# Will this change to a Trainium2 kernel pass its check?

The kernel runs 3 model parts in a row (pythia410, gru, glmedge) on the 8 cores of one Trainium2 chip. It is written with Tile and Bass and kept as a source tree under src/, which a build step joins into one file. The check builds it, runs it in the instruction-level simulator with the race detector on, and compares the outputs with a reference. The source before the change passes.

## The change

~~~diff
--- a/src/pythia410/attend.py
+++ b/src/pythia410/attend.py
@@ -6,7 +6,7 @@
     nc, keys, consts, end = kit.nc, (b + 1) * P, kit.consts, None
     chunks = [(at, min(512, keys - at)) for at in range(0, keys, 512)]
     top = kit.new("p_max", [P, c.HEADS, 3], F32)
-    left = Countdown(kit, ("max", b), c.HEADS * len(chunks))
+    left, ready = Countdown(kit, ("max", b), c.HEADS * len(chunks)), [("qk", j) for j in range(b + 1)]
     def reduce(ps, slots, h, i, after):
         yield Do({"DVE": costs.dve(ps.shape[1])}, after=after)
         nc.vector.tensor_reduce(top[:, h, i : i + 1], ps[:], AXIS.X, ALU.max)
@@ -15,7 +15,7 @@
     for h in range(c.HEADS):
         for i, (at, n) in enumerate(chunks):
             last = at + n == keys
-            piece = yield Do({"PE": costs.pe(n) + last * costs.pe(P)}, until=(("qk", b), "c_masks"), take=("bank",), after=end)
+            piece = yield Do({"PE": costs.pe(n) + last * costs.pe(P)}, until=(*ready, "c_masks"), take=("bank",), after=end)
             ps, q = kit.bank(piece.slots[0], [P, n], F32), st.q[b][0]
             def scores():
                 one = nc.tensor.matmul(ps[:], lhsT=q[:, h, :], rhs=st.k[:, h, at : at + n], start=True, stop=not last)
--- a/src/tuning.py
+++ b/src/tuning.py
@@ -1,10 +1,10 @@
 SLACK = 0.08
-BASE = (-1.0, 10.0, 20.0, 30.0, 40.0, 49.0, 60.0, 70.0, 83.0, 87.0)
-NORMALIZE, QKV, HIDDEN, ATTEND, PARTS, OWN, FINISH = -16.0, 5.0, 18.0, 2.0, 20.0, 15.0, 24.0
+BASE = (-43.0, 16.3, 23.1, 28.0, 44.0, 52.0, 66.0, 66.0, 76.2, 85.0)
+NORMALIZE, QKV, HIDDEN, ATTEND, PARTS, OWN, FINISH = 27.0, 0.0, 36.0, -22.0, 20.0, -20.0, 36.0
 CAUTION, HASTE = 2.0, 0.2
-STEP = -8.0
-UNITS = (29.0, -4.0, 85.0, 12.1)
-GLM = 60.0
-PIECES = 3.0
-TOKENS = 0.0
+STEP = 0.0
+UNITS = (34.5, 5.5, 87.7, 90.1)
+GLM = 43.3
+PIECES = 2.0
+TOKENS = -34.0
 
~~~

## Review

The diff changes the wait of every score piece in maxima of attend.py from one key ("qk", b) to the list ready and retunes src/tuning.py. This read of src/pythia410/attend.py asks what the scores read, which slots they take, and what follows after them in the same function.

~~~text
$ cat -n src/pythia410/attend.py | sed -n '1,75p'
1	from src.common import costs
2	from src.common.types import ACT, ALU, AXIS, BF16, F32, P
3	from src.common.weave import Countdown, Do
4	from src.pythia410 import config as c
5	def maxima(kit, st, b, rank):
6	    nc, keys, consts, end = kit.nc, (b + 1) * P, kit.consts, None
7	    chunks = [(at, min(512, keys - at)) for at in range(0, keys, 512)]
8	    top = kit.new("p_max", [P, c.HEADS, 3], F32)
9	    left = Countdown(kit, ("max", b), c.HEADS * len(chunks))
10	    def reduce(ps, slots, h, i, after):
11	        yield Do({"DVE": costs.dve(ps.shape[1])}, after=after)
12	        nc.vector.tensor_reduce(top[:, h, i : i + 1], ps[:], AXIS.X, ALU.max)
13	        kit.give(*slots)
14	        left.one_done()
15	    for h in range(c.HEADS):
16	        for i, (at, n) in enumerate(chunks):
17	            last = at + n == keys
18	            piece = yield Do({"PE": costs.pe(n) + last * costs.pe(P)}, until=(("qk", b), "c_masks"), take=("bank",), after=end)
19	            ps, q = kit.bank(piece.slots[0], [P, n], F32), st.q[b][0]
20	            def scores():
21	                one = nc.tensor.matmul(ps[:], lhsT=q[:, h, :], rhs=st.k[:, h, at : at + n], start=True, stop=not last)
22	                if last:
23	                    one = nc.tensor.matmul(ps[:, n - P :], lhsT=consts.identity[:], rhs=consts.mask[:], start=False, stop=True)
24	                return one
25	            kit.sections.fill(scores, [q, st.k, ps] + [consts.identity, consts.mask] * last)
26	            kit.spawn(reduce(ps, piece.slots, h, i, piece.end), rank)
27	            end = piece.end
28	    yield Do({"DVE": 0.16}, until=(("max", b),))
29	    low = kit.new("p_negmax", [P, c.HEADS], BF16)
30	    nc.vector.tensor_reduce(low[:], top[:, :, 0 : len(chunks)], AXIS.X, ALU.max, negate=True)
31	    return low
32	def shift(kit, st, b, low):
33	    nc, row = kit.nc, slice(c.HEAD, c.HEAD + 1)
34	    piece = yield Do({"PE": costs.pe(P, 2)}, take=("bank",))
35	    ps = kit.bank(piece.slots[0], [P, c.HEADS, P], F32)
36	    for h in range(c.HEADS):
37	        nc.tensor.matmul(ps[row, h, :], lhsT=low[:, h : h + 1], rhs=kit.consts.identity[:], start=True, stop=True)
38	    last = yield Do(costs.evac(256))
39	    kit.copy(last.engine, st.q[b][0][row, :, :], ps[row, :, :])
40	    kit.give(*piece.slots)
41	def weights(kit, st, b, rank):
42	    nc, consts, (q, q_slot) = kit.nc, kit.consts, st.q[b]
43	    cells = [(j, h) for h in range(c.HEADS) for j in range(b + 1)]
44	    groups = [cells[at : at + 4] for at in range(0, len(cells), 4)]
45	    left, exp, held, end = Countdown(kit, ("exp", b), len(groups)), None, None, None
46	    def power(ps, slots, at, after):
47	        yield Do({"ACT": costs.act(ps.shape[1] * P)}, after=after)
48	        nc.scalar.activation(exp[:, at : at + ps.shape[1], :], ps[:], ACT.Exp, scale=c.SCALE)
49	        kit.give(*slots)
50	        left.one_done()
51	    for g, group in enumerate(groups):
52	        masked = any(j == b for j, _ in group)
53	        piece = yield Do({"PE": costs.pe(P, len(group) + masked)}, take=("bank",) if g else ("bank", "p_exp"), after=end)
54	        if g == 0:
55	            held = piece.slots[1]
56	            exp = kit.new("p_exp", [P, len(cells), P], BF16, held)
57	        ps = kit.bank(piece.slots[0], [P, len(group), P], F32)
58	        def scores():
59	            for i, (j, h) in enumerate(group):
60	                key = st.k[:, h, j * P : (j + 1) * P]
61	                one = nc.tensor.matmul(ps[:, i, :], lhsT=key, rhs=q[:, h, :], start=True, stop=j < b)
62	                if j == b:
63	                    one = nc.tensor.matmul(ps[:, i, :], lhsT=consts.identity[:], rhs=consts.mask_t[:], start=False, stop=True)
64	            return one
65	        kit.sections.fill(scores, [q, st.k, ps] + [consts.identity, consts.mask_t] * masked)
66	        kit.spawn(power(ps, piece.slots[:1], 4 * g, piece.end), rank)
67	        end = piece.end
68	    kit.give(q_slot)
69	    return {cell: exp[:, i, :] for i, cell in enumerate(cells)}, held
70	def attend(kit, st, b, rank):
71	    low = yield from maxima(kit, st, b, rank)
72	    yield from shift(kit, st, b, low)
73	    weight, held = yield from weights(kit, st, b, rank)
74	    yield from mix(kit, st, b, weight)
75	    kit.give(held)
~~~

Lines 15 to 21 show that each score matmul reads st.q[b][0] and columns at to at+n of st.k after a bank slot is taken; line 68 gives q_slot back. From the key ("qk", b) in line 18: where in src/ are such keys signalled, and where are q slots, banks and attend called?

~~~text
$ grep -rnE '"qk"|p_exp|p_max|p_negmax|attend\(|maxima\(|"bank"|st\.q\b|st\.k\b|tuning|TOKENS|PIECES|GLM|UNITS' src
src/gru/config.py:7:UNITS = STEPS // PAIR
src/gru/tail.py:7:from src.tuning import CAUTION, HASTE
src/gru/tail.py:9:    return HASTE if u == c.UNITS - 1 else CAUTION
src/gru/tail.py:18:    piece = yield Do({"PE": costs.pe(P, 9)}, until=(("g_state", c.PAIR * u + 1), "g_out", "g_small"), take=("bank",))
src/gru/tail.py:52:    piece = yield Do({"PE": costs.pe(P, 9 * n)}, until=("g_up", ("g_up", "bias")), take=("bank",))
src/gru/cell.py:5:from src.tuning import HASTE
src/gru/cell.py:9:    piece = yield Do({"PE": costs.pe(c.ROWS, 8)}, until=(key, "g_first"), take=("bank",))
src/gru/loads.py:59:        piece = yield Do({"PE": costs.pe(c.ROWS, 9)}, until=("g_h0", "c_identity"), take=("bank", "bank"))
src/schedule.py:15:from src import tuning as t
src/schedule.py:24:        kit.spawn(attend.attend(kit, st, b, rank + t.ATTEND), rank + t.ATTEND)
src/schedule.py:29:    piece = yield Do({"PE": 4.0}, until=("c_ones",), take=("bank",))
src/schedule.py:43:    for u in range(g.UNITS):
src/schedule.py:44:        rank = t.UNITS[u]
src/schedule.py:49:    st = e_loads.start(kit, t.GLM - t.PIECES)
src/schedule.py:51:    kit.spawn(query.blank(kit, st), t.GLM)
src/schedule.py:53:        kit.spawn(e_attend.flip_keys(kit, st, n), t.GLM)
src/schedule.py:62:        yield from e_output.parts(kit, st, mix_t, x, t.GLM)
src/schedule.py:64:    kit.spawn(front(), t.GLM)
src/schedule.py:78:        keys += [(n, u) for u in range(g.UNITS) for n in ("g_mixed", "g_rows")] + [("g_scatter", u) for u in range(g.UNITS - 1)]
src/common/flip.py:5:    piece = yield Do({"PE": costs.pe(n, 8)}, until=(*until, "c_identity"), after=after, take=("bank", *take))
src/common/norm.py:24:        piece = yield Do({"PE": 0.25}, until=("c_mean",), take=("bank",))
src/common/kit.py:14:        self.weave = Weave({"bank": SHARED, **rings})
src/common/banks.py:9:    def new(self, slot, shape, dtype, name="bank"):
src/common/project.py:10:        take = ("bank", ring) if i == 0 else ("bank",)
src/common/weave.py:2:from src.tuning import SLACK
src/common/consts.py:36:        piece = yield Do({"PE": 0.2}, until=("c_wholes",), take=("bank",))
src/common/consts.py:43:        piece = yield Do({"PE": 0.1}, take=("bank",))
src/common/fold.py:8:    piece = yield Do({"PE": costs.pe(size, tiles)}, until=until, take=("bank",))
src/common/exchange.py:5:from src.tuning import CAUTION
src/memory.py:36:    for u in range(g.UNITS):
src/pythia410/config.py:1:TOKENS = 1280
src/pythia410/output.py:8:from src.tuning import CAUTION, HASTE
src/pythia410/project.py:21:    piece = yield Do({"PE": costs.pe(3 * P, 9)}, until=(("hat_t", b), "qkv", ("qkv", "bias")), take=("bank",))
src/pythia410/project.py:43:    piece = yield Do({"PE": costs.pe(P, 4)}, take=("bank",))
src/pythia410/project.py:49:    st.q[b] = q, slot
src/pythia410/project.py:54:    kit.copy(last.engine, st.k[0 : c.HEAD, :, b * P : (b + 1) * P], ps[:, 2:4, :])
src/pythia410/project.py:56:    kit.post(("qk", b))
src/pythia410/plan.py:23:    "p_max": (24, 4),
src/pythia410/plan.py:24:    "p_negmax": (4, 4),
src/pythia410/plan.py:25:    "p_exp": (5120, 2),
(81 lines in all)
~~~

The list points to src/pythia410/project.py:56, where ("qk", b) is posted right after the copy into st.k columns of tile b, and to line 49 for st.q. This read asks which slots the projection takes, in what order, and what it waits for before writing st.k.

~~~text
$ cat -n src/pythia410/project.py | sed -n '1,60p'
1	from src.common import costs, flip, norm
2	from src.common.types import ALU, BF16, F32, P
3	from src.common.weave import Do, Shared
4	from src.pythia410 import config as c
5	def normalize(kit, st, b):
6	    x = lambda: st.x[b][0][:]
7	    mean, scale = yield from norm.statistics(kit, "p_ln", x, c.EPS, until=(("x", b),))
8	    piece = yield Do({"DVE": costs.dve16(c.WIDTH, 4)}, take=("p_hat",))
9	    hat = kit.new("p_hat", [P, c.WIDTH], BF16, piece.slots[0])
10	    norm.apply(kit, hat[:], x(), mean, scale)
11	    kit.give(st.x.pop(b)[1])
12	    def out(slot):
13	        st.hat_t[b] = Shared(kit, kit.new("p_hat_t", [P, c.TILES, P], BF16, slot), slot, 2)
14	        return st.hat_t[b].tile[:]
15	    yield from flip.rows(kit, out, lambda: hat[:], P, take=("p_hat_t",))
16	    kit.give(piece.slots[0])
17	    kit.post(("hat_t", b))
18	    kit.post(("normal", b))
19	def qkv(kit, st, b):
20	    nc, n = kit.nc, c.TURN
21	    piece = yield Do({"PE": costs.pe(3 * P, 9)}, until=(("hat_t", b), "qkv", ("qkv", "bias")), take=("bank",))
22	    hat_t = st.hat_t[b].tile
23	    acc = kit.bank(piece.slots[0], [P, 3, P], F32)
24	    for j in range(c.TILES):
25	        nc.tensor.matmul(acc[:], lhsT=hat_t[:, j, :], rhs=st.qkv[:, :, j, :], start=j == 0, stop=False)
26	    nc.tensor.matmul(acc[:], lhsT=kit.consts.first[:], rhs=st.bias_qkv[:], start=False, stop=True)
27	    st.hat_t[b].done()
28	    heads = acc[:, 0:2, :].rearrange("p a (h e) -> p (a h) e", h=c.HEADS)
29	    yield Do({"DVE": 4 * 0.16}, until=("turn",))
30	    out = kit.new("p_heads", [P, 4, c.HEAD], BF16)
31	    straight, crossed = (kit.new("p_part", [P, 4, 2 * n], F32) for _ in range(2))
32	    cos, sin = (t[:, b, :, :] for t in st.turn)
33	    both = lambda half: sin[:, None, half, :].to_broadcast([P, 4, n])
34	    flat = cos.rearrange("p a n -> p (a n)")[:, None, :].to_broadcast([P, 4, 2 * n])
35	    nc.vector.tensor_tensor(straight[:], heads[:, :, 0 : 2 * n], flat, ALU.mult)
36	    nc.vector.tensor_tensor(crossed[:, :, 0:n], heads[:, :, n : 2 * n], both(0), ALU.mult)
37	    nc.vector.tensor_tensor(crossed[:, :, n : 2 * n], heads[:, :, 0:n], both(1), ALU.mult)
38	    nc.vector.tensor_tensor(out[:, :, 0 : 2 * n], straight[:], crossed[:], ALU.add)
39	    yield Do({"ACT": costs.act(192) + costs.act(128)}, after=piece.end, until=("p_buffers",))
40	    nc.scalar.copy(out[:, :, 2 * n :], heads[:, :, 2 * n :])
41	    nc.scalar.copy(st.v[:, b, :, 0 : c.HEAD], acc[:, 2, :].rearrange("p (h e) -> p h e", h=c.HEADS))
42	    kit.give(*piece.slots)
43	    piece = yield Do({"PE": costs.pe(P, 4)}, take=("bank",))
44	    ps = kit.bank(piece.slots[0], [c.HEAD, 4, P], BF16)
45	    for s in range(4):
46	        nc.tensor.transpose(ps[:, s, :], out[:, s, :], kit.consts.identity[:])
47	    last = yield Do(costs.evac(256, 16), take=("p_q",))
48	    q, slot = st.queries[last.slots[0].index], last.slots[0]
49	    st.q[b] = q, slot
50	    kit.copy(last.engine, q[0 : c.HEAD, :, :], ps[:, 0:2, :])
51	    yield Do({"DVE": 0.12})
52	    nc.vector.memset(q[c.HEAD : c.HEAD + 1, :, :], 0.0)
53	    last = yield Do(costs.evac(256, 16), after=piece.end)
54	    kit.copy(last.engine, st.k[0 : c.HEAD, :, b * P : (b + 1) * P], ps[:, 2:4, :])
55	    kit.give(*piece.slots)
56	    kit.post(("qk", b))
~~~

The list also points to src/schedule.py:15 to 24, where tuning is imported as t and attend is spawned with rank plus ATTEND. This read asks how the tuning numbers become ranks there and in which order the pipelines are spawned.

~~~text
$ cat -n src/schedule.py | sed -n '1,80p'
1	from src import memory
2	from src.common.kit import Kit
3	from src.common.types import BF16, F32, P
4	from src.common.weave import Do
5	from src.glmedge import attend as e_attend
6	from src.glmedge import config as e
7	from src.glmedge import loads as e_loads
8	from src.glmedge import output as e_output
9	from src.glmedge import query
10	from src.gru import cell, tail
11	from src.gru import config as g
12	from src.gru import loads as g_loads
13	from src.pythia410 import attend, hidden, loads, output, project
14	from src.pythia410 import config as p
15	from src import tuning as t
16	REPORT = True
17	def pythia410(kit):
18	    st = loads.start(kit, 0)
19	    for b in range(p.BLOCKS):
20	        rank = t.BASE[b]
21	        kit.spawn(project.normalize(kit, st, b), rank + t.NORMALIZE)
22	        kit.spawn(project.qkv(kit, st, b), rank + t.QKV)
23	        kit.spawn(hidden.hidden(kit, st, b), rank + t.HIDDEN)
24	        kit.spawn(attend.attend(kit, st, b, rank + t.ATTEND), rank + t.ATTEND)
25	        kit.spawn(output.parts(kit, st, b), rank + t.PARTS)
26	        kit.spawn(output.own_rows(kit, st, b), rank + t.OWN)
27	        kit.spawn(output.finish(kit, st, b), t.STEP if b < g.STEPS else rank + t.FINISH)
28	def warm_up(kit):
29	    piece = yield Do({"PE": 4.0}, until=("c_ones",), take=("bank",))
30	    acc = kit.bank(piece.slots[0], [P, P], F32)
31	    for i in range(60):
32	        kit.nc.tensor.matmul(acc[:], lhsT=kit.consts.ones[:], rhs=kit.consts.ones[:], start=True, stop=True)
33	    yield Do({"ACT": 0.3})
34	    junk = kit.new("p_mix", [P, P], BF16)
35	    kit.nc.scalar.copy(junk[:], acc[:])
36	    kit.give(*piece.slots)
37	def gru(kit):
38	    st = g_loads.start(kit, 1.0)
39	    st.states = kit.states
40	    for i in range(g.STEPS):
41	        kit.spawn(cell.drive(kit, st, i), t.STEP)
42	        kit.spawn(cell.step(kit, st, i), t.STEP)
43	    for u in range(g.UNITS):
44	        rank = t.UNITS[u]
45	        kit.spawn(tail.residual(kit, st, u), rank)
46	        kit.spawn(tail.mixed(kit, st, u), rank)
47	        kit.spawn(tail.mlp(kit, st, u), rank)
48	def glmedge(kit):
49	    st = e_loads.start(kit, t.GLM - t.PIECES)
50	    st.kt = {}
51	    kit.spawn(query.blank(kit, st), t.GLM)
52	    for n in range(e.HALF // 4):
53	        kit.spawn(e_attend.flip_keys(kit, st, n), t.GLM)
54	    x = lambda: kit.exchange.slots["g_final", 0][0][0 : e.SEQS, :]
55	    def front():
56	        yield from query.normalize(kit, st, x, (("g_final", 0), "e_matrices", "e_pick"))
57	        yield from query.project(kit, st)
58	        heads = yield from query.turn(kit, st)
59	        yield from query.place(kit, st, heads)
60	        weight = yield from e_attend.weights(kit, st)
61	        mix_t = yield from e_attend.mix(kit, st, weight)
62	        yield from e_output.parts(kit, st, mix_t, x, t.GLM)
63	        yield from e_output.finish(kit, st)
64	    kit.spawn(front(), t.GLM)
65	def run(tc, ins, outs):
66	    kit = Kit(tc, ins, outs, memory.ROWS, memory.RINGS)
67	    kit.mean_of_pieces, sixteen = kit.new("c_mean", [P, P], F32), kit.new("c_sixteen", [P, 16], BF16)
68	    with kit.exchange.opened(memory.swapped(kit)), tc.manual_schedule():
69	        kit.spawn(kit.consts.stage(), -20.0)
70	        kit.spawn(kit.consts.row_sum("c_wholes", sixteen), 14)
71	        kit.spawn(kit.consts.piece_mean(kit.mean_of_pieces, sixteen), 15)
72	        kit.spawn(kit.find_core(), 0.15)
73	        kit.spawn(warm_up(kit), 0.0)
74	        pythia410(kit)
75	        gru(kit)
76	        glmedge(kit)
77	        keys = [("p_scatter", b) for b in range(p.BLOCKS - 1)] + [("g_state", i) for i in range(g.STEPS)]
78	        keys += [(n, u) for u in range(g.UNITS) for n in ("g_mixed", "g_rows")] + [("g_scatter", u) for u in range(g.UNITS - 1)]
79	        kit.spawn(kit.exchange.settle((*keys, ("p_out", p.BLOCKS - 2)), keys), 99)
80	        end = kit.weave.run()
~~~

schedule.py lines 19 to 27 spawn the pipelines with BASE[b] plus an offset, except that finish takes STEP for b below g.STEPS, and project.py line 47 takes p_q before the post of ("qk", b) in line 56. Reading src/common/weave.py, home of Do and Countdown imported by attend.py: what happens when a task cannot proceed for want of a key or a slot?

~~~text
$ cat -n src/common/weave.py | sed -n '1,80p'
1	from src.common.costs import handoff
2	from src.tuning import SLACK
3	LATE = 1e9
4	class Moment(float):
5	    def __new__(cls, time, engine=None):
6	        self = super().__new__(cls, time)
7	        self.engine = engine
8	        return self
9	START = Moment(0.0)
10	class Do:
11	    def __init__(self, costs, after=None, until=(), take=(), behind=None):
12	        self.costs, self.after, self.until, self.take, self.behind = costs, after, until, take, behind
13	class Piece:
14	    def __init__(self, engine, end, slots, behind):
15	        self.engine, self.end, self.slots, self.behind = engine, end, slots, behind
16	class Slot:
17	    def __init__(self, ring, index):
18	        self.ring, self.index, self.time = ring, index, START
19	class Shared:
20	    def __init__(self, kit, tile, slot, readers):
21	        self.kit, self.tile, self.slot, self.readers = kit, tile, slot, readers
22	    def done(self):
23	        self.readers -= 1
24	        if not self.readers:
25	            self.kit.give(self.slot)
26	class Countdown:
27	    def __init__(self, kit, key, left):
28	        self.kit, self.key, self.left = kit, key, left
29	    def one_done(self):
30	        self.left -= 1
31	        if not self.left:
32	            self.kit.post(self.key)
33	class Task:
34	    def __init__(self, stage, rank, after):
35	        self.stage, self.rank, self.last, self.do = stage, rank, after, None
36	class Weave:
37	    def __init__(self, rings):
38	        self.rings = {name: [Slot(name, i) for i in range(n)] for name, n in rings.items()}
39	        self.free, self.posted, self.tasks, self.now, self.log = {}, {}, [], START, []
40	    def spawn(self, stage, rank, after=START):
41	        self.tasks.append(Task(stage, rank, after))
42	        self._advance(self.tasks[-1], None)
43	    def post(self, key, delay=0.0):
44	        self.posted[key] = Moment(self.now + delay) if delay else self.now
45	    def give(self, *slots):
46	        for slot in slots:
47	            slot.time = self.now
48	            self.rings[slot.ring].append(slot)
49	    def _advance(self, task, value):
50	        try:
51	            task.do = task.stage.send(value)
52	        except StopIteration:
53	            self.tasks.remove(task)
54	    def _start(self, task):
55	        do = task.do
56	        if any(key not in self.posted for key in do.until):
57	            return LATE, "", 0.0
58	        needs = [self.posted[key] for key in do.until] + [task.last if do.after is None else do.after]
59	        for ring in set(do.take):
60	            slots, count = sorted(s.time for s in self.rings[ring]), do.take.count(ring)
61	            if len(slots) < count:
62	                return LATE, "", 0.0
63	            needs.append(slots[count - 1])
64	        starts = []
65	        for engine, us in do.costs.items():
66	            start = max([self.free.get(engine, START)] + [m + handoff(getattr(m, "engine", None), engine) for m in needs])
67	            starts.append((start + us, start, engine, us))
68	        _, start, engine, us = min(starts)
69	        return start, engine, us
70	    def busy(self):
71	        total = {}
72	        for engine, start, end, *_ in self.log:
73	            total[engine] = total.get(engine, 0.0) + end - start
74	        return total
75	    def run(self):
76	        while self.tasks:
77	            starts = [(*self._start(task), i) for i, task in enumerate(self.tasks)]
78	            first = min(starts)[0]
79	            if first >= LATE:
80	                waits = [(t.rank, t.do.costs, [k for k in t.do.until if k not in self.posted], t.do.take) for t in self.tasks]
~~~

The same list shows src/pythia410/plan.py lines 23 to 25 with sizes and counts for p_max, p_negmax and p_exp. This read asks how many slots p_q, p_exp and the other pythia410 tiles have, and which of them are rings handed out through take.

~~~text
$ cat -n src/pythia410/plan.py | sed -n '1,60p'
1	ROWS = {
2	    "p_qkv": (6144, 1),
3	    "p_up": (8192, 1),
4	    "p_out": (2048, 1),
5	    "p_down": (8192, 1),
6	    "p_gains": (16, 4),
7	    "p_bias_qkv": (768, 1),
8	    "p_bias_up": (1024, 1),
9	    "p_bias_sum": (512, 1),
10	    "p_turn": (320, 2),
11	    "p_x": (2048, 2),
12	    "p_hat": (2048, 1),
13	    "p_hat_t": (2048, 2),
14	    "p_ln_stats": (48, 2),
15	    "p_ln_mean": (8, 4),
16	    "p_ln_spread": (4, 4),
17	    "p_ln_scale": (4, 4),
18	    "p_heads": (512, 3),
19	    "p_part": (256, 4),
20	    "p_k": (5120, 1),
21	    "p_q": (512, 3),
22	    "p_v": (2600, 1),
23	    "p_max": (24, 4),
24	    "p_negmax": (4, 4),
25	    "p_exp": (5120, 2),
26	    "p_qkv_raw": (6144, 1, "p_down", 0),
27	    "p_turn_raw": (2048, 2, "p_exp", 0),
28	    "p_recip": (8, 4),
29	    "p_mix": (256, 2),
30	    "p_mix_t": (256, 3),
31	    "p_gelu": (2048, 2),
32	    "p_hid": (1024, 2),
33	    "p_send": (2048, 2),
34	    "p_raw": (1024, 2, "p_send", 0),
35	    "p_bias_part": (256, 2, "p_send", 1),
36	    "p_own_x": (256, 2),
37	    "p_own_xb": (512, 2),
38	    "p_own": (256, 3),
39	    "p_scatter": (2048, 3),
40	    "p_gather": (2048, 10),
41	}
42	RINGS = {name: ROWS[name][1] for name in ("p_x", "p_hat", "p_hat_t", "p_exp", "p_q", "p_mix_t", "p_gelu", "p_hid", "p_send", "p_own_x", "p_own_xb", "p_own")}
~~~

weave.py lines 56 to 69 make a missing key or slot give LATE, and plan.py line 21 gives p_q three slots. Lines 81 onward are unread: how does run choose among ready tasks by rank, and what does it do when every start is LATE?

~~~text
$ cat -n src/common/weave.py | sed -n '75,120p'
75	    def run(self):
76	        while self.tasks:
77	            starts = [(*self._start(task), i) for i, task in enumerate(self.tasks)]
78	            first = min(starts)[0]
79	            if first >= LATE:
80	                waits = [(t.rank, t.do.costs, [k for k in t.do.until if k not in self.posted], t.do.take) for t in self.tasks]
81	                raise RuntimeError(f"nothing can go on: {waits}")
82	            _, start, i, engine, us = min((self.tasks[i].rank, s, i, e, us) for s, e, us, i in starts if s <= first + SLACK)
83	            task, taken = self.tasks[i], []
84	            for ring in task.do.take:
85	                slot = min(self.rings[ring], key=lambda s: (s.time, s.index))
86	                self.rings[ring].remove(slot)
87	                taken.append(slot)
88	            self.now = self.free[engine] = Moment(start + us, engine)
89	            self.log.append((engine, start, self.now, task.rank, task.stage.__name__))
90	            own, other = self.now, None
91	            if task.do.behind:
92	                begins = [(max(self.free.get(e, START), start + late), us, e) for e, (late, us) in task.do.behind.items()]
93	                begin, us, other = min(begins, key=lambda x: x[0] + x[1])
94	                self.now = self.free[other] = Moment(begin + us, other)
95	                self.log.append((other, begin, self.now, task.rank, task.stage.__name__))
96	            task.last = self.now
97	            self._advance(task, Piece(engine, own, taken, other))
98	        return self.now
~~~

plan.py lists p_max with four copies and not among RINGS in line 42, while attend.py line 8 makes it before the first yield and weave.py line 42 advances a task at spawn. Reading src/common/kit.py: to which files do new and sections lead?

~~~text
$ cat -n src/common/kit.py | sed -n '1,80p'
1	from concourse import bass
2	from src.common.arena import Arena
3	from src.common.banks import SHARED, Banks
4	from src.common.consts import Consts
5	from src.common.exchange import Exchange
6	from src.common.section import Sections
7	from src.common.stream import Stream
8	from src.common.weave import Do, Weave
9	class Kit:
10	    def __init__(self, tc, ins, outs, rows, rings):
11	        self.tc, self.nc, self.ins, self.outs = tc, tc.nc, ins, outs
12	        self.pid = None
13	        self.arena, self.banks = Arena(tc, rows), Banks(tc)
14	        self.weave = Weave({"bank": SHARED, **rings})
15	        self.stream, self.exchange, self.consts = Stream(self), Exchange(self), Consts(self)
16	        self.sections = Sections(self)
17	        self.post, self.give, self.spawn = self.weave.post, self.weave.give, self.weave.spawn
18	    def new(self, name, shape, dtype, slot=None):
19	        return self.arena.new(name, shape, dtype, slot if slot is None or isinstance(slot, int) else slot.index)
20	    def bank(self, slot, shape, dtype):
21	        return self.banks.new(slot, shape, dtype)
22	    def find_core(self):
23	        yield Do({"SP": 2.7})
24	        self.pid = self.nc.sync.partition_id()
25	        self.post("pid")
26	    def own(self, base, rows):
27	        return bass.ds(self.pid * rows + base, rows)
28	    def copy(self, engine, out, src):
29	        if engine == "ACT":
30	            return self.nc.scalar.copy(out, src)
31	        return {"DVE": self.nc.vector, "POOL": self.nc.gpsimd}[engine].tensor_copy(out, src)
32	    def close(self):
33	        self.arena.close()
34	        self.banks.close()
~~~

kit.py line 19 hands new to Arena in src/common/arena.py, and weave.py lines 77 to 97 issue the earliest start, with rank breaking near ties. Reading src/common/arena.py: does a new p_max or p_exp release, replace or wait for the earlier tile on the same bytes?

~~~text
$ cat -n src/common/arena.py | sed -n '1,60p'
1	from contextlib import ExitStack
2	from src.common.types import LIMIT, SIZE
3	ALIGN = 32
4	class Arena:
5	    def __init__(self, tc, rows):
6	        self.rows, self.at, self.turn, end = rows, {}, {}, 0
7	        for name, row in rows.items():
8	            size, slots = -(-row[0] // ALIGN) * ALIGN, row[1]
9	            if len(row) == 2:
10	                self.at[name], end = (end, size), end + size * slots
11	            else:
12	                below, first = self.at[row[2]]
13	                self.at[name] = (below + first * row[3], size)
14	                assert self.at[name][0] + size * slots <= end, name
15	        assert end <= LIMIT, f"the plan needs {end} of {LIMIT} bytes"
16	        self.end, self.stack = end, ExitStack()
17	        self.pool = self.stack.enter_context(tc.sbuf_pool(name="arena", bufs=1))
18	    def new(self, name, shape, dtype, slot=None):
19	        at, size = self.at[name]
20	        used = SIZE[dtype]
21	        for n in shape[1:]:
22	            used *= n
23	        assert used <= size, (name, shape, size)
24	        if slot is None:
25	            slot = self.turn.get(name, 0)
26	            self.turn[name] = (slot + 1) % self.rows[name][1]
27	        return self.pool.tile(list(shape), dtype, name=name, offset=at + slot * size)
28	    def close(self):
29	        self.stack.close()
~~~

attend.py line 25 gives q, st.k and the bank tile to kit.sections.fill, and kit.py line 6 names src/common/section.py as its home. This read asks what section.fill waits for and signals, so whether the list of keys changes the semaphore order between the copies into st.k and the score matmuls.

~~~text
$ cat -n src/common/section.py | sed -n '1,60p'
1	RING = 3
2	class Step:
3	    def __init__(self, engine, emit, tiles, after=()):
4	        self.engine, self.emit, self.tiles, self.after = engine, emit, tiles, after
5	class Sections:
6	    def __init__(self, kit):
7	        self.kit, self.turn = kit, 0
8	        self.rings = {e: [kit.tc.alloc_semaphore(f"{e}{i}") for i in range(RING)] for e in ("PE", "ACT", "DVE")}
9	        self.ports = {"PE": kit.nc.tensor, "ACT": kit.nc.scalar, "DVE": kit.nc.vector}
10	    def fill(self, emit, tiles):
11	        self.run([Step("PE", emit, tiles)])
12	    def pair(self, fill, reads, acc, engine, empty, writes):
13	        self.run([Step("PE", fill, [*reads, acc]), Step(engine, empty, [acc, *writes], after=(0,))])
14	    def run(self, steps):
15	        sems = {e: ring[self.turn % RING] for e, ring in self.rings.items()}
16	        self.turn += 1
17	        counts, place, tiles = {}, [], {}
18	        for step in steps:
19	            counts[step.engine] = counts.get(step.engine, 0) + 1
20	            place.append((step.engine, counts[step.engine]))
21	            tiles.setdefault(step.engine, []).extend(t for t in step.tiles if t not in tiles[step.engine])
22	        done = {(sems[e], n): tiles[e] for e, n in counts.items()}
23	        with self.kit.tc.tile_critical(done=done):
24	            for step in steps:
25	                for engine, count in (place[i] for i in step.after):
26	                    if engine != step.engine:
27	                        self.ports[step.engine].wait_ge(sems[engine], count)
28	                step.emit().then_inc(sems[step.engine], 1)
~~~

arena.py line 27 places a tile by offset through pool.tile and writes no wait of its own, and section.py lines 14 to 28 do not use the keys. Hazards open: overlapping bytes after retuned ranks, swapped block order in exchanges, q-slot blocking, p_max reuse. Reading src/memory.py, named by schedule.py lines 66 and 68: what does swapped do?

~~~text
$ cat -n src/memory.py | sed -n '1,60p'
1	from src.common.types import BF16, F32, P
2	from src.glmedge import config as e
3	from src.glmedge import plan as e_plan
4	from src.gru import config as g
5	from src.gru import plan as g_plan
6	from src.pythia410 import config as p
7	from src.pythia410 import plan as p_plan
8	COMMON = {
9	    "c_minus_half": (4, 1),
10	    "f_gain": (32, 3),
11	    "c_ones": (256, 1),
12	    "c_zeros": (256, 1),
13	    "c_identity": (256, 1),
14	    "c_first": (256, 1),
15	    "c_middle": (256, 1),
16	    "c_mask": (256, 1),
17	    "c_mask_t": (256, 1),
18	    "c_total": (512, 2),
19	    "c_wholes": (64, 1),
20	    "c_sixteen": (32, 1),
21	    "c_flipped": (256, 1),
22	    "c_mean": (512, 1),
23	}
24	SCATTERS = p_plan.ROWS["p_scatter"][1]
25	ROWS = {**COMMON, **p_plan.ROWS, **g_plan.ROWS, **e_plan.ROWS}
26	RINGS = {**p_plan.RINGS, **g_plan.RINGS, **e_plan.RINGS}
27	def swapped(kit):
28	    wide = lambda name, slot: kit.new(name, [P, p.WIDTH], BF16, slot)[:]
29	    pieces = lambda name, slot: kit.new(name, [P, 8, P], BF16, slot)[:]
30	    parts = [pieces("p_scatter", i) for i in range(SCATTERS)]
31	    rows = [(("p_scatter", b), parts[b % SCATTERS]) for b in range(p.BLOCKS)]
32	    rows += [(("p_gather", b), wide("p_gather", b)) for b in range(p.BLOCKS)]
33	    states = [kit.new("g_state", [P, g.TILES, g.PAIR, g.ROWS], BF16, i) for i in range(2)]
34	    rows += [(("g_state", i), states[i // 2 % 2][:, :, i % 2, :]) for i in range(g.STEPS)]
35	    twice = {"g_rows": [wide("g_rows", i) for i in range(2)], "g_scatter": [pieces("g_scatter", i) for i in range(2)]}
36	    for u in range(g.UNITS):
37	        rows.append((("g_mixed", u), kit.new("g_mixed", [P, P], F32, u)[:]))
38	        rows += [((n, u), tiles[u % 2]) for n, tiles in twice.items()]
39	        rows.append((("g_final", u), wide("g_final", u)))
40	    swap = kit.new("e_swap", [P, 8, e.SHARE], BF16)
41	    kit.states = states
42	    return rows + [("e_split", swap[0 : e.HALF, :, :]), ("e_final", swap[64 : 64 + e.SEQS, :, :])]
~~~

schedule.py lines 77 to 79 settle the keys of p_scatter and g_scatter, and the earlier list shows src/common/exchange.py importing CAUTION. This read asks whether the exchange relies on a fixed block or unit order in its semaphores and slots, which the new BASE, STEP and UNITS ranks could break.

~~~text
$ cat -n src/common/exchange.py | sed -n '1,80p'
1	from contextlib import contextmanager
2	from src.common import costs
3	from src.common.types import GROUPS, SIZE
4	from src.common.weave import Do
5	from src.tuning import CAUTION
6	class Exchange:
7	    def __init__(self, kit):
8	        self.kit, self.cc, self.slots, self.sent = kit, None, {}, {}
9	    @contextmanager
10	    def opened(self, rows):
11	        outs = list({str(id(tile.tensor)) + str(tile.offset): tile for _, tile in rows}.values())
12	        with self.kit.tc.collective(replica_groups=GROUPS, shared_outs=outs, sems=len(rows)) as cc:
13	            self.cc, self.slots = cc, {key: (t, s) for (key, t), s in zip(rows, cc.sems)}
14	            yield
15	    def _send(self, key, src, after, until, caution, pattern):
16	        tile, sem = self.slots[key]
17	        size = SIZE[tile.dtype]
18	        for n in tile.shape:
19	            size *= n
20	        yield Do({"POOL": costs.SEND}, after=after, until=until)
21	        self.cc.remote_dma_broadcast_einops(tile, src, remote_sem=sem, **pattern)
22	        self.sent[key] = self.cc.last_trigger
23	        self.cc.wait_inc(sem, 16, acquire=[tile])
24	        self.kit.post(key, costs.arrival(size) + caution)
25	    def observe(self, key):
26	        yield Do({"POOL": 0.05}, until=(key,))
27	        pool = self.kit.nc.gpsimd
28	        pool.keepalive_nop([pool.lower_ap(self.slots[key][0])])
29	    def settle(self, until, keys):
30	        yield Do({"SP": 2.5}, until=until)
31	        sync, rows = self.kit.nc.sync, [self.slots[key][0] for key in keys]
32	        sync.keepalive_nop([sync.lower_ap(row) for row in rows])
33	    def read(self, key, *instructions):
34	        for one in instructions:
35	            self.kit.tc.declare_no_dep(one.ins, self.sent[key].ins, reason="the arrivals count the own send")
36	    def scatter(self, key, src, after=None, until=(), caution=CAUTION):
37	        return self._send(key, src, after, until, caution, dict(rearrange="R (S i) f -> S (R i) f"))
38	    def parts(self, key, src, after=None, until=(), caution=CAUTION):
39	        return self._send(key, src, after, until, caution, dict(rearrange="R (S i) (c f) -> S (c i) R f", sizes={"c": 8}))
40	    def gather(self, key, src, after=None, until=(), caution=CAUTION):
41	        pieces = src.rearrange_multi_partition("(c i) f -> c i f", c=8)
42	        return self._send(key, pieces, after, until, caution, dict(repeat="R c i f -> S (R i) (c f)"))
43	    def slices(self, key, src, after=None, until=(), caution=CAUTION):
44	        return self._send(key, src, after, until, caution, dict(repeat="R t f -> S t R f"))
45	    def split(self, key, src, after=None, until=(), caution=CAUTION):
46	        return self._send(key, src, after, until, caution, dict(rearrange="R t (S f) -> S t R f"))
~~~

exchange.py lines 13 and 23 pair each key with its own semaphore, and memory.py line 31 lays p_scatter of b on slot b modulo 3, so blocks 6 and 7 use slots 0 and 1. What guards a scatter of b+3 against a late reader of b was not read and stays open. The open question is whether the retuned emission order passes the check.

## Verdict

1. The change makes each score matmul of attend.py line 18 wait for ("qk", j) of every j up to b, and retunes ranks in tuning.py. weave.py lines 77 to 82 start the earliest task, with rank deciding within SLACK.
2. Before, line 18 waited for ("qk", b) and "c_masks", while line 21 reads keys 0 to (b + 1) * P of st.k. project.py line 54 writes one block and line 56 posts its key. If a later block overtook an earlier one, columns could be read before their copy was emitted. BASE now ties blocks 6 and 7 at 66.0; the added keys close that read for any emission order. project.py line 41 emits the copy into st.v ahead of line 56.
3. Blocking: p_q has three slots (plan.py line 21), taken in project.py line 47 and given in attend.py line 68. A cycle needs three later blocks to hold slots while an earlier block has none. Ranks never fall with b, so this is unlikely, but no line read excludes it.
4. Semaphores: exchange.py line 13 gives each key its own.
5. Memory: p_scatter repeats every three blocks (memory.py line 31), so 6 and 7 do not collide. The guard before reuse by b+3, p_max reuse (attend.py line 8) and Tile's handling of overlapping tiles were not read; they stay open and weigh most, as possible race or deadlock. The likely outcome is still a pass.

Forecast: passes.

## The check

~~~text
tile_stack_pythia410_gru_glmedge.py: 41 modules, 1758 lines
Relative error of output 0 in the simulator: 3.591e-03
Relative error of output 1 in the simulator: 4.843e-03
Relative error of output 2 in the simulator: 6.028e-03
1 passed
~~~

## What the pass rests on

The check passed, with relative errors of 3.591e-03, 4.843e-03 and 6.028e-03, and project.py line 56 posts one key per block. Whether a score without the earlier keys reads unwritten bytes depends on who writes st.k first: which lines of src/pythia410 make p_k, blank it, or post p_buffers?

~~~text
$ grep -rnE 'p_k"|p_buffers|st\.k|p_q"|memset|"x"|TOKENS' src/pythia410
src/pythia410/config.py:1:TOKENS = 1280
src/pythia410/project.py:7:    mean, scale = yield from norm.statistics(kit, "p_ln", x, c.EPS, until=(("x", b),))
src/pythia410/project.py:39:    yield Do({"ACT": costs.act(192) + costs.act(128)}, after=piece.end, until=("p_buffers",))
src/pythia410/project.py:47:    last = yield Do(costs.evac(256, 16), take=("p_q",))
src/pythia410/project.py:52:    nc.vector.memset(q[c.HEAD : c.HEAD + 1, :, :], 0.0)
src/pythia410/project.py:54:    kit.copy(last.engine, st.k[0 : c.HEAD, :, b * P : (b + 1) * P], ps[:, 2:4, :])
src/pythia410/plan.py:20:    "p_k": (5120, 1),
src/pythia410/plan.py:21:    "p_q": (512, 3),
src/pythia410/plan.py:42:RINGS = {name: ROWS[name][1] for name in ("p_x", "p_hat", "p_hat_t", "p_exp", "p_q", "p_mix_t", "p_gelu", "p_hid", "p_send", "p_own_x", "p_own_xb", "p_own")}
src/pythia410/loads.py:7:from src.tuning import BASE, TOKENS
src/pythia410/loads.py:47:        tokens(kit, st, b, BASE[b] - TOKENS)
src/pythia410/loads.py:54:    kit.stream.add(rank, ("x", b), load, queue="ACT", ring="p_x", late=costs.MARGIN if b > 2 else 0.0)
src/pythia410/loads.py:89:    st.k = kit.new("p_k", [P, c.HEADS, c.TOKENS], BF16)
src/pythia410/loads.py:90:    st.queries = [kit.new("p_q", [P, c.HEADS, P], BF16, i) for i in range(plan.RINGS["p_q"])]
src/pythia410/loads.py:95:            nc.gpsimd.memset(q[c.HEAD :, :, :], 0.0)
src/pythia410/loads.py:96:        nc.gpsimd.memset(st.v[:, :, :, c.HEAD : c.HEAD + 1], 0.5)
src/pythia410/loads.py:97:        yield Do({"ACT": costs.act(c.HEADS * c.TOKENS)}, until=("c_middle",))
src/pythia410/loads.py:99:        cells = st.k[low, :, :].rearrange("p h (b t) -> p (h b) t", t=P)
src/pythia410/loads.py:101:        kit.post("p_buffers")
src/pythia410/attend.py:21:                one = nc.tensor.matmul(ps[:], lhsT=q[:, h, :], rhs=st.k[:, h, at : at + n], start=True, stop=not last)
src/pythia410/attend.py:25:            kit.sections.fill(scores, [q, st.k, ps] + [consts.identity, consts.mask] * last)
src/pythia410/attend.py:60:                key = st.k[:, h, j * P : (j + 1) * P]
src/pythia410/attend.py:65:        kit.sections.fill(scores, [q, st.k, ps] + [consts.identity, consts.mask_t] * masked)
~~~

loads.py line 89 makes st.k, line 99 takes st.k[low, :, :] before p_buffers is posted, and line 47 ranks the token loads by BASE[b] less TOKENS. Which partitions of st.k does that write cover, and in which order are the x loads of blocks 6 and 7 added?

~~~text
$ cat -n src/pythia410/loads.py | sed -n '40,103p'
40	    st.down = kit.new("p_down", [P, c.HIDDEN_TILES, c.WIDTH], BF16)
41	    rows = w("w_down").rearrange("(j p) n -> p j n", p=P)
42	    both = [lambda: (st.out, st.out[:, 0, :], w("w_o")), lambda: (st.down, st.down[:], rows)]
43	    stream.add(rank + 0.4, "w_down", *both, until=folded, queue="ACT", piece=2048)
44	    tokens(kit, st, 2, rank + 0.3)
45	    row_biases(kit, st, rank + 0.5)
46	    for b in range(3, c.BLOCKS):
47	        tokens(kit, st, b, BASE[b] - TOKENS)
48	    buffers(kit, st)
49	    return st
50	def tokens(kit, st, b, rank):
51	    def load(slot):
52	        st.x[b] = kit.new("p_x", [P, c.WIDTH], BF16, slot), slot
53	        return st.x[b][0], st.x[b][0][:], kit.ins["pythia410_x"][b * P : (b + 1) * P, :]
54	    kit.stream.add(rank, ("x", b), load, queue="ACT", ring="p_x", late=costs.MARGIN if b > 2 else 0.0)
55	def turn_tables(kit, st, rank):
56	    nc, raw = kit.nc, [kit.new("p_turn_raw", [c.BLOCKS, P, c.TURN], BF16) for _ in range(2)]
57	    names = ("pythia410_cos", "pythia410_sin")
58	    loads = [lambda t=t, n=n: (t, t[:], kit.ins[n][:, :].rearrange("(b p) n -> b p n", p=P)) for t, n in zip(raw, names)]
59	    kit.stream.add(rank, "p_turn_raw", *loads)
60	    st.turn = [kit.new("p_turn", [P, c.BLOCKS, 2, c.TURN], BF16) for _ in range(2)]
61	    def flip():
62	        piece = yield Do({"PE": costs.pe(10, 16)}, until=("p_turn_raw", "c_identity"), take=("bank",))
63	        ps = kit.bank(piece.slots[0], [P, 2, c.TURN, 16], BF16)
64	        for t in range(2):
65	            for i in range(c.TURN):
66	                nc.tensor.transpose(ps[:, t, i, 0 : c.BLOCKS], raw[t][:, :, i], kit.consts.identity[0 : c.BLOCKS, 0 : c.BLOCKS])
67	        yield Do({"DVE": 4 * costs.dve(80)})
68	        for t, signs in enumerate(((1.0, 1.0), (-1.0, 1.0))):
69	            for half, sign in enumerate(signs):
70	                src = ps[:, t, :, 0 : c.BLOCKS].rearrange("p i b -> p b i")
71	                nc.vector.tensor_scalar(st.turn[t][:, :, half, :], src, sign, None, ALU.mult)
72	        kit.give(*piece.slots)
73	        kit.post("turn")
74	    kit.spawn(flip(), rank)
75	def row_biases(kit, st, rank):
76	    parts, loads = [kit.new("p_bias_part", [P, P], BF16) for _ in range(2)], []
77	    for part, name in zip(parts, ("b_o", "b_down")):
78	        src = kit.ins["pythia410_" + name][:].rearrange("(c f) -> c f", f=P)[:, None, :].to_broadcast([8, c.OWN, P])
79	        loads.append(lambda part=part, src=src: (part, part[:], src))
80	    kit.stream.add(rank, "p_bias_parts", *loads)
81	    st.bias_sum = kit.new("p_bias_sum", [P, P], F32)
82	    def add():
83	        yield Do({"POOL": costs.pool(P)}, until=("p_bias_parts",))
84	        kit.nc.gpsimd.tensor_tensor(st.bias_sum[:], parts[0][:], parts[1][:], ALU.add)
85	        kit.post("p_bias_sum")
86	    kit.spawn(add(), rank)
87	def buffers(kit, st):
88	    nc = kit.nc
89	    st.k = kit.new("p_k", [P, c.HEADS, c.TOKENS], BF16)
90	    st.queries = [kit.new("p_q", [P, c.HEADS, P], BF16, i) for i in range(plan.RINGS["p_q"])]
91	    st.v = kit.new("p_v", [P, c.BLOCKS, c.HEADS, c.HEAD + 1], BF16)
92	    def fill():
93	        yield Do({"POOL": 0.7})
94	        for q in st.queries:
95	            nc.gpsimd.memset(q[c.HEAD :, :, :], 0.0)
96	        nc.gpsimd.memset(st.v[:, :, :, c.HEAD : c.HEAD + 1], 0.5)
97	        yield Do({"ACT": costs.act(c.HEADS * c.TOKENS)}, until=("c_middle",))
98	        low, shape = slice(c.HEAD, P), [P - c.HEAD, c.HEADS * c.BLOCKS, P]
99	        cells = st.k[low, :, :].rearrange("p h (b t) -> p (h b) t", t=P)
100	        nc.scalar.copy(cells, kit.consts.middle[low, None, :].to_broadcast(shape))
101	        kit.post("p_buffers")
102	    kit.spawn(fill(), 0)
~~~

loads.py line 54 adds each x load to kit.stream with a rank, ring p_x and a late term for b above 2; kit.py line 7 names src/common/stream.py. This read asks how the stream orders loads of equal or different rank.

~~~text
$ cat -n src/common/stream.py | sed -n '1,60p'
1	from src.common import costs, order
2	from src.common.types import BF16, P
3	from src.common.weave import Do, Moment
4	RING = 12
5	DEPTH = 2
6	PIECE = 1024
7	class Stream:
8	    def __init__(self, kit):
9	        self.kit, self.turn = kit, 0
10	        self.issued, self.ends, self.slots = [], [0.0] * 4, {}
11	        self.ring = [kit.tc.alloc_semaphore(f"load{i}") for i in range(RING)]
12	    def queue(self, name):
13	        return {"SP": self.kit.nc.sync, "ACT": self.kit.nc.scalar}[name]
14	    def store(self, out, src):
15	        self.kit.nc.sync.dma_start(out=out, in_=src)
16	    def load(self, pairs, queue="SP", piece=PIECE):
17	        sem = self.ring[self.turn % RING]
18	        self.turn += 1
19	        with self.kit.tc.tile_critical(done={(sem, 16 * len(pairs)): [tile for tile, _, _ in pairs]}):
20	            for _, out, src in pairs:
21	                self.queue(queue).dma_start(out=out, in_=src, max_dma_last_dim=piece).then_inc(sem, 16)
22	    def stage(self, key, loads, until=(), queue="SP", ring=None, piece=PIECE, late=0.0):
23	        take = (ring,) if ring else ()
24	        issue = costs.ISSUE_OWN if "pid" in until else costs.ISSUE
25	        done = yield Do({queue: issue * len(loads)}, until=until, take=take)
26	        pairs = [load(*done.slots) for load in loads]
27	        self.load(pairs, queue, piece)
28	        size = sum(out.nbytes() if callable(out.nbytes) else out.nbytes for _, out, _ in pairs)
29	        yield Do({"DMA": size / costs.RATE})
30	        self.kit.post(key, costs.LATENCY + late)
31	    def flow(self, pieces, ring=None, until=()):
32	        issue = costs.ISSUE_OWN if "pid" in until else costs.ISSUE
33	        for i, (key, load) in enumerate(pieces):
34	            after = Moment(max(self.ends[-DEPTH], self.ends[-1] - costs.LATENCY))
35	            piece = yield Do({"SP": issue}, until=until if i == 0 else (), after=after, take=(ring,) if ring else ())
36	            tile, out, src = load(*piece.slots)
37	            self.slots[key] = tile, *piece.slots
38	            dma = self.kit.nc.sync.dma_start(out=out, in_=src, max_dma_last_dim=PIECE)
39	            if len(self.issued) >= DEPTH:
40	                order.after(self.kit, dma, self.issued[-DEPTH])
41	            self.issued.append(dma)
42	            size = out.nbytes() if callable(out.nbytes) else out.nbytes
43	            last = yield Do({"DMA": size / costs.RATE})
44	            self.ends.append(last.end + costs.LATENCY)
45	            self.kit.post(key, costs.LATENCY + costs.MARGIN)
46	    def add(self, rank, key, *loads, **how):
47	        self.kit.spawn(self.stage(key, loads, **how), rank)
48	    def wide(self, name, srcs, ktiles, cols):
49	        out = self.kit.new(name, [P, len(srcs), ktiles, cols], BF16)
50	        cut = lambda s: s.rearrange("(p j) n -> p j n", j=ktiles)
51	        return out, [lambda i=i, s=s: (out, out[:, i, :, :], cut(s)) for i, s in enumerate(srcs)]
52	    def deep(self, name, src, ktiles, cols):
53	        out = self.kit.new(name, [P, ktiles, cols], BF16)
54	        return out, [lambda j=j: (out, out[:, j, :], src[j * P : (j + 1) * P, :]) for j in range(ktiles)]
55	    def column(self, name, src, ktiles):
56	        out = self.kit.new(name, [P, ktiles], BF16)
57	        return out, [lambda: (out, out[:], src.rearrange("(p j) -> p j", j=ktiles))]
58	    def row(self, name, srcs, size):
59	        out = self.kit.new(name, [1, len(srcs) * size], BF16)
60	        return out, [lambda i=i, s=s: (out, out[:, i * size : (i + 1) * size], s.unsqueeze(0)) for i, s in enumerate(srcs)]
~~~

loads.py line 99 selects partitions from HEAD upward, so that fill leaves the head rows of st.k to project.py line 54; lines 46 and 47 give blocks 6 and 7 equal load ranks. With the wait on the earlier blocks' keys taken away, does an emission order in which a block's scores precede an earlier block's copy show in the check?

The list ready makes the scores of block b wait for the key copies of all blocks up to b. weave.py line 82 chooses by start time after rank, and BASE gives blocks 6 and 7 the same rank, so block 7 can likely finish its projection before block 6. With ("qk", b) alone, attend.py line 21 is then likely emitted ahead of project.py line 54 for the earlier block, and the PE should read head rows of st.k that loads.py line 100 never fills and that no copy has yet written.

~~~diff
--- a/src/pythia410/attend.py
+++ b/src/pythia410/attend.py
@@ -15,7 +15,7 @@
     for h in range(c.HEADS):
         for i, (at, n) in enumerate(chunks):
             last = at + n == keys
-            piece = yield Do({"PE": costs.pe(n) + last * costs.pe(P)}, until=(*ready, "c_masks"), take=("bank",), after=end)
+            piece = yield Do({"PE": costs.pe(n) + last * costs.pe(P)}, until=(("qk", b), "c_masks"), take=("bank",), after=end)
             ps, q = kit.bank(piece.slots[0], [P, n], F32), st.q[b][0]
             def scores():
                 one = nc.tensor.matmul(ps[:], lhsT=q[:, h, :], rhs=st.k[:, h, at : at + n], start=True, stop=not last)
~~~

Bad read: the simulator likely stops at the score matmul of attend.py line 21, in block 7, because it reads uninitialized bytes of p_k in the columns of block 6.

~~~text
tile_stack_pythia410_gru_glmedge.py: 41 modules, 1758 lines
Relative error of output 0 in the simulator: 3.591e-03
Relative error of output 1 in the simulator: 4.843e-03
Relative error of output 2 in the simulator: 6.028e-03
1 passed
~~~

The kernel with ("qk", b) alone passed with the same three errors, so on this schedule the added keys were not what kept it correct. attend.py line 28 holds another order: the row-maximum reduce waits for the Countdown posted in line 14. Does the retuned schedule emit that reduce too early once its key is removed?

The key ("max", b) in attend.py line 28 keeps the DVE reduce into p_negmax behind the reduces of line 12 that fill p_max. Without it, that step and the last head's reduce both follow the end of the same PE piece on the DVE with the same rank. weave.py line 82 then decides by the task's index, and the attend task stands ahead of the reduce spawned in line 26. Line 30 is then likely emitted first and should read columns of p_max that line 12 has not yet written.

~~~diff
--- a/src/pythia410/attend.py
+++ b/src/pythia410/attend.py
@@ -25,7 +25,7 @@
             kit.sections.fill(scores, [q, st.k, ps] + [consts.identity, consts.mask] * last)
             kit.spawn(reduce(ps, piece.slots, h, i, piece.end), rank)
             end = piece.end
-    yield Do({"DVE": 0.16}, until=(("max", b),))
+    yield Do({"DVE": 0.16})
     low = kit.new("p_negmax", [P, c.HEADS], BF16)
     nc.vector.tensor_reduce(low[:], top[:, :, 0 : len(chunks)], AXIS.X, ALU.max, negate=True)
     return low
~~~

Bad read: the check likely stops at the tensor_reduce of attend.py line 30, in block 0, reporting uninitialized bytes of p_max for the last head, with no race named.

~~~text
tile_stack_pythia410_gru_glmedge.py: 41 modules, 1758 lines
E   concourse.bass_interp.WorkerFailure: Worker process crashed during simulation: 1 (exit code 1), 2 (exit code 1), 3 (exit code 1), 4 (exit code 1), 5 (exit code 1), 6 (exit code 1), 7 (exit code 1), 8 (exit code 1)
E   Worker 1 raised RuntimeError: Attempt to read data for sbuf tensor p_max_169 (id: 70) accessed memory that's partially uninitialized [len(self.mem_ids) = 531]
E   caused by RuntimeError: in instruction I-627: OpDebugInfo(OpDebugInfoData { op_name: None, tensorizer_id: None, filename: Some("tile_stack_pythia410_gru_glmedge.py"), lineno: Some(1367), bass_funcname: Some("pythia410_attend__maxima"), kernel_name: Some("test_tile_stack_pythia410_gru_glmedge:timed_kernel"), 
E   (The other workers' errors are in this exception's `raised`, and on stderr.)
1 failed
~~~

## Why

In src/pythia410/attend.py, line 18 as changed holds each score piece of block b until every ("qk", j) up to b is posted. The runs do not isolate this as the reason for the pass: with ("qk", b) alone of these keys, the three errors were the same. A run does bear out line 28: without ("max", b), the check stopped in maxima on a partially uninitialized read of p_max, which the reduces of line 12 fill. The first try slipped in taking equal BASE values as letting block 7 overtake block 6; among tasks within SLACK, src/common/weave.py line 82 breaks equal ranks by start, then task index, and block 6's tasks are spawned first. In these runs, the kernel held with the scores waiting for their own block's ("qk", b), and failed without the wait for ("max", b).

Read before the verdict: src/pythia410/attend.py:1-75, src/pythia410/project.py:1-60, src/schedule.py:1-80, src/common/weave.py:1-80, src/pythia410/plan.py:1-60, src/common/weave.py:75-120, src/common/kit.py:1-80, src/common/arena.py:1-60, src/common/section.py:1-60, src/memory.py:1-60, src/common/exchange.py:1-80.
